# Will this change to a Trainium2 kernel pass its check?

The kernel runs 3 model parts in a row (nemotron, olmoe, olmo) on the 8 cores of one Trainium2 chip. It is written with Tile and Bass and kept as a source tree under src/, which a build step joins into one file. The check builds it, runs it in the instruction-level simulator with the race detector on, and compares the outputs with a reference. The source before the change passes.

## The change

~~~diff
--- a/src/common/gains.py
+++ b/src/common/gains.py
@@ -8,15 +8,15 @@
             rows += length // P
         assert rows <= P
         self.rows = rows
-    def plan(self, first, last):
+    def plan(self, first, built, last):
         return [
-            Buf("gain_rows", (self.rows, P), BF16, first, first),
+            Buf("gain_rows", (self.rows, P), BF16, first, built),
             Buf("gain16", (P, self.rows), BF16, first, last),
             Buf("gain32", (P, self.rows), F32, first, last),
         ]
     def load(self, p):
         for name, (row, n) in self.at.items():
-            p.nc.scalar.dma_start(out=p.arena["gain_rows"][row : row + n, :], in_=p.ins[name][:].rearrange("(j p) -> j p", p=P))
+            p.nc.gpsimd.dma_start(out=p.arena["gain_rows"][row : row + n, :], in_=p.ins[name][:].rearrange("(j p) -> j p", p=P))
     def build(self, p, bank):
         nc, a = p.nc, p.arena
         ps = a.psum(bank, (P, self.rows), BF16, "gains")
--- a/src/common/rope.py
+++ b/src/common/rope.py
@@ -3,7 +3,7 @@
     for k, src in enumerate((cos_src, sin_src)):
         for i, a in enumerate(range(0, rows, P)):
             n = min(P, rows - a)
-            p.nc.scalar.dma_start(out=raw[:n, k, i, 0], in_=src[a : a + n, :])
+            p.nc.gpsimd.dma_start(out=raw[:n, k, i, 0], in_=src[a : a + n, :])
 def build(p, rows, half, raw, cos_t, sin_t, bank):
     nc, arena = p.nc, p.arena
     ps = arena.psum(bank, (2 * half, 2, rows), raw.dtype, "rope_t")
--- a/src/common/stream.py
+++ b/src/common/stream.py
@@ -1,7 +1,11 @@
 from collections import deque
+from dataclasses import dataclass
+from concourse import mybir
 from src.common.arena import USABLE
 from src.common.types import BF16, BYTES, P
 PAD = 16
+IN_FLIGHT = 7 * 2**17
+SYNC = mybir.DependencyInfo(mybir.DependencyClass.Sync, mybir.DependencyReason.DATA)
 class Weights:
     def __init__(self, tile, run):
         self.tile, self.run = tile, run
@@ -10,45 +14,77 @@
         assert d + n <= self.run
         start = r * (self.run + PAD) + d
         return self.tile[:, j, start : start + n]
+@dataclass
+class Item:
+    name: str
+    src: object
+    shape: tuple
+    run: int
+    runs: int
+    parts: int
+    nbytes: int
+class Bytes:
+    def __init__(self, size):
+        self.free, self.clock = [(0, size, 0)], 0
+    def take(self, n):
+        best = None
+        for i, (lo, _, _) in enumerate(self.free):
+            end, since = lo, 0
+            for a, b, t in self.free[i:]:
+                if a != end or end >= lo + n:
+                    break
+                end, since = b, max(since, t)
+            if end >= lo + n and (best is None or since < best[0]):
+                best = (since, lo)
+        if best is None:
+            return None
+        lo, hi = best[1], best[1] + n
+        self.free = sorted(x for a, b, t in self.free for x in ((a, min(b, lo), t), (max(a, hi), b, t)) if x[0] < x[1])
+        return lo
+    def give(self, lo, hi):
+        self.clock += 1
+        self.free = sorted([*self.free, (lo, hi, self.clock)])
 class Stream:
-    def __init__(self, nc, arena):
-        self.nc, self.arena = nc, arena
+    def __init__(self, tc, arena):
+        self.tc, self.nc, self.arena = tc, tc.nc, arena
         self.base = -(-arena.top // 64) * 64
-        self.size = USABLE - self.base
-        self.pos = 0
-        self.waiting = deque()
-        self.live = {}
-        self.tiles = {}
+        self.bytes = Bytes(USABLE - self.base)
+        self.waiting, self.live, self.tiles = deque(), {}, {}
+        self.flying = deque()
     def load(self, name, src, shape, run=None, parts=1):
         run = run or shape[2]
         runs = shape[2] // run
         assert runs * run == shape[2] and (runs == 1 or parts == shape[1])
         row = shape[2] if runs == 1 else runs * (run + PAD)
         n = -(-shape[1] * row * BYTES[BF16] // 64) * 64
-        if self.pos + n > self.size:
-            self.pos = 0
-        assert n <= self.size, (name, n, self.size)
-        self.waiting.append((name, src, (*shape[:2], row), run, runs, parts, self.pos, self.pos + n))
-        self.pos += n
+        self.waiting.append(Item(name, src, (*shape[:2], row), run, runs, parts, n))
     def pump(self):
         while self.waiting:
-            name, src, shape, run, runs, parts, lo, hi = self.waiting[0]
-            if any(lo < b and a < hi for a, b in self.live.values()):
+            item = self.waiting[0]
+            lo = self.bytes.take(item.nbytes)
+            if lo is None:
                 return
             self.waiting.popleft()
-            self.live[name] = (lo, hi)
-            t = self.arena.raw(shape, BF16, self.base + lo, name)
-            self.tiles[name] = Weights(t, run)
-            step = shape[1] // parts
-            for a in range(0, shape[1], step):
-                if runs == 1:
-                    self.nc.sync.dma_start(out=t[:, a : a + step], in_=src[:, a : a + step])
-                else:
-                    dst = t[:, a].rearrange("p (r n) -> p r n", r=runs)[:, :, :run]
-                    self.nc.sync.dma_start(out=dst, in_=src[:, a].rearrange("p (r n) -> p r n", r=runs))
+            self.live[item.name] = (lo, lo + item.nbytes)
+            t = self.arena.raw(item.shape, BF16, self.base + lo, item.name)
+            self.tiles[item.name] = Weights(t, item.run)
+            step = item.shape[1] // item.parts
+            for a in range(0, item.shape[1] if item.src is not None else 0, step):
+                dst, src = t[:, a : a + step], item.src[:, a : a + step]
+                if item.runs > 1:
+                    dst = t[:, a].rearrange("p (r n) -> p r n", r=item.runs)[:, :, : item.run]
+                    src = item.src[:, a].rearrange("p (r n) -> p r n", r=item.runs)
+                self._start(dst, src, step * item.runs * item.run * BYTES[BF16] * P)
+    def _start(self, dst, src, nbytes):
+        load = self.nc.sync.dma_start(out=dst, in_=src)
+        while sum(n for _, n in self.flying) + nbytes > IN_FLIGHT and self.flying:
+            last, _ = self.flying.popleft()
+            if sum(n for _, n in self.flying) + nbytes <= IN_FLIGHT or not self.flying:
+                self.tc.add_manual_dep(load.ins, last.ins.name, SYNC, reason="bytes in flight")
+        self.flying.append((load, nbytes))
     def done(self, *names):
         for name in names:
-            del self.live[name]
+            self.bytes.give(*self.live.pop(name))
         self.pump()
     def __getitem__(self, name):
         assert name in self.live, f"{name} is not loaded"
--- a/src/nemotron/plan.py
+++ b/src/nemotron/plan.py
@@ -2,7 +2,7 @@
 from src.common.types import BF16, F32, P
 from src.nemotron import config as c
 STAGES = ["n_norm", "n_qkv", "n_attn", "n_out", "n_up", "n_down", "n_hand"]
-LATE = "e_out"
+LATE = "e_up"
 def block_bufs(b):
     n, t = b.n, b.tag
     norm, qkv, attn, out, up, down, hand = STAGES
@@ -27,26 +27,27 @@
         ("u", (P, c.TILES, n), F32, out, end),
         ("sq", (P, c.TILES, n), F32, out, out),
         ("ug", (P, c.TILES * b.wide), BF16, norm, up),
-        ("ugall", (P, 8, c.TILES * b.wide), BF16, out, end),
-        ("st", (1, 2 * n), F32, out, end),
-        ("stall", (8, 2 * n), F32, out, end),
-        ("mr", (P, 4, n), F32, up, end),
-        ("tmp0", (P, 3, n), F32, up, end),
-        ("tmp1", (P, 3, n), F32, up, end),
-        ("hid", (P, c.FT, n), BF16, up, end),
+        ("ugall", (P, 8, c.TILES * b.wide), BF16, out, up),
+        ("st", (1, 2 * n), F32, out, up),
+        ("stall", (8, 2 * n), F32, out, up),
+        ("mr", (P, 4, n), F32, up, down),
+        ("tmp0", (P, 3, n), F32, up, down),
+        ("tmp1", (P, 3, n), F32, up, down),
+        ("hid", (P, c.FT, n), BF16, up, down),
         ("part", (P, 8, c.TILES * n), BF16, down, end),
         ("recv", (P, 8, c.TILES * n), BF16, down, end),
         ("y", (P, c.TILES * n), BF16, hand, end),
     ]
     return [Buf(f"n_{name}{t}", shape, dtype, first, last.get(end_at, end_at)) for name, shape, dtype, first, end_at in table]
 BUFS = [
-    Buf("n_rope", (P, 2, 2, 2, c.ROPE_HALF), BF16, "n_norm", "n_norm"),
-    Buf("n_gbrow", (24, 256), BF16, "n_norm", "n_norm"),
-    Buf("n_gb", (P, 2, c.CH), F32, "n_norm", "n_norm"),
+    Buf("n_rope", (P, 2, 2, 2, c.ROPE_HALF), BF16, "n_norm", "n_qkv"),
+    Buf("n_scr", (c.B.n, c.D), BF16, "n_norm", "n_qkv"),
+    Buf("n_gbrow", (24, 256), BF16, "n_norm", "n_qkv"),
+    Buf("n_gb", (P, 2, c.CH), F32, "n_norm", "n_qkv"),
     Buf("n_cos", (64, c.T), BF16, "n_norm", "n_attn"),
     Buf("n_sin", (64, c.T), BF16, "n_norm", "n_attn"),
     Buf("n_pTBB", (64, c.HEADS, 64), BF16, "n_attn", "n_out"),
-    Buf("n_gw", (P, c.FT, 2), F32, "n_up", LATE),
+    Buf("n_gw", (P, c.FT, 2), F32, "n_up", "n_hand"),
     Buf("n_yallB", (P, 8, c.TILES * 64), BF16, "n_hand", LATE),
     Buf("n_out0", (P, c.D // 2), BF16, "n_hand", LATE),
     Buf("n_out1", (P, c.D // 2), BF16, "n_hand", LATE),
--- a/src/nemotron/prenorm.py
+++ b/src/nemotron/prenorm.py
@@ -6,30 +6,44 @@
     x = ins["nemotron_x"]
     for k in range(3):
         nc.sync.dma_start(out=a["n_xA"][:, 1024 * k : 1024 * (k + 1)], in_=x[: c.A.n, 1024 * k : 1024 * (k + 1)])
+    nc.sync.dma_start(out=a["n_xB"][:], in_=x[c.B.at :, :])
     for k, name in enumerate(("nemotron_g_a", "nemotron_b_a")):
         nc.scalar.dma_start(out=a["n_gbrow"][12 * k : 12 * (k + 1), :], in_=ins[name][:].rearrange("(a n) -> a n", n=256))
+def load_late(p):
+    nc, a, ins = p.nc, p.arena, p.ins
     rope.load(p, ins["nemotron_cos"], ins["nemotron_sin"], c.T, c.ROPE_HALF, a["n_rope"][:])
-    nc.sync.dma_start(out=a["n_xB"][:], in_=x[c.B.at :, :])
     for b in c.BLOCKS:
-        nc.gpsimd.dma_start(out=a[f"n_own{b.tag}"][:], in_=x[b.at : b.at + b.n, p.cols(c.COLS)])
+        nc.gpsimd.dma_start(out=a[f"n_own{b.tag}"][:], in_=ins["nemotron_x"][b.at : b.at + b.n, p.cols(c.COLS)])
 def gains(p, bank):
     nc, a = p.nc, p.arena
     ps = a.psum(bank, (P, 2, 24), BF16, "gb")
     for b in range(2):
         nc.tensor.transpose(ps[:, b], a["n_gbrow"][:, b::2], a["ident"][:24, :24])
     nc.vector.tensor_copy(a["n_gb"][:].rearrange("p k (a b) -> p k a b", b=2), ps[:].rearrange("p b (k a) -> p k a b", k=2))
-    ug = a["n_ugA"][:].rearrange("p (i t) -> p i t", i=c.TILES)
+def gains_behind(p):
+    ug = p.arena["n_ugA"][:].rearrange("p (i t) -> p i t", i=c.TILES)
     for k, name in enumerate(("nemotron_g_m", "nemotron_b_m")):
-        nc.vector.tensor_copy(ug[:, :, c.A.n + k], p.gains.bf16(p, name))
-def normalize(p, b):
-    nc, x, stat = p.nc, p.arena[f"n_x{b.tag}"], p.arena[f"n_stat{b.tag}"]
+        p.nc.vector.tensor_copy(ug[:, :, c.A.n + k], p.gains.bf16(p, name))
+def normalize_a(p):
+    nc, x, stat = p.nc, p.arena["n_xA"], p.arena["n_statA"]
     six = stat[:, 0:36].rearrange("p (n s) -> p n s", s=6)
     for i in range(6):
         nc.vector.bn_stats(six[:, i], x[:, 512 * i : 512 * (i + 1)])
     nc.vector.bn_aggr(stat[:, 60:62], six)
     norms.rsqrt(p, stat[:, 61:62], stat[:, 61:62], 1.0, c.EPS)
     nc.vector.tensor_scalar(x[:], x[:], stat[:, 60:61], stat[:, 61:62], ALU.subtract, ALU.mult)
-def turn(p, b, banks):
+def mean_b(p):
+    nc, x, stat, n = p.nc, p.arena["n_xB"], p.arena["n_statB"], c.B.n
+    scratch = p.arena["n_scr"][:]
+    nc.scalar.activation(scratch, x[:], ACT.Copy, accum_out=stat[:, 0:1])
+    nc.vector.tensor_scalar(stat[:, 60:61], stat[:, 0:1], 1.0 / c.D, None, ALU.mult)
+    nc.vector.tensor_scalar(stat[:, 1:2], stat[:, 0:1], -1.0 / c.D, None, ALU.mult)
+def normalize_b(p):
+    nc, x, stat = p.nc, p.arena["n_xB"], p.arena["n_statB"]
+    nc.scalar.activation(p.arena["n_scr"][:], x[:], ACT.Square, bias=stat[:, 1:2], accum_out=stat[:, 2:3])
+    norms.rsqrt(p, stat[:, 61:62], stat[:, 2:3], 1.0 / c.D, c.EPS)
+    nc.gpsimd.tensor_scalar(x[:], x[:], stat[:, 60:61], stat[:, 61:62], ALU.subtract, ALU.mult)
+def turn(p, b, banks, on_act):
     nc, a = p.nc, p.arena
     x, h = a[f"n_x{b.tag}"], a[f"n_h{b.tag}"]
     per = 8
@@ -41,10 +55,11 @@
         for j in range(per):
             i = k + j
             gain, bias = (a["n_gb"][:, k, i : i + 1] for k in range(2))
-            if i % 2 == 0:
+            if i % 2 >= on_act:
                 nc.vector.tensor_scalar(h[:, i], ps[:, j], gain, bias, ALU.mult, ALU.add)
             else:
                 nc.scalar.activation(h[:, i], ps[:, j], ACT.Identity, scale=gain, bias=bias)
+        yield
 def own_slice(p, b, bank):
     nc, a = p.nc, p.arena
     own, stat, mean, n = a[f"n_own{b.tag}"], a[f"n_stat{b.tag}"], a[f"n_meanb{b.tag}"], b.n
--- a/src/nemotron/qkv.py
+++ b/src/nemotron/qkv.py
@@ -7,16 +7,16 @@
     a, b = divmod(d, 2)
     tiles = [w[f"n_wq{k}"](a, c.COLS * b + P * i) for i in range(c.HEADS)] + [w[f"n_wk{k}"](a, c.HD * b)]
     return tiles, w[f"n_wv{k}"](a, c.HD * b)
-def multiply(p, b, banks):
-    nc, a, h = p.nc, p.arena, p.arena[f"n_h{b.tag}"]
-    qk = a.psum(banks[0], (P, c.HEADS + 1, b.n), F32, "qk")
-    v = a.psum(banks[1], (b.n, c.HD), F32, "v")
+def tiles(p, b, banks):
+    return p.arena.psum(banks[0], (P, c.HEADS + 1, b.n), F32, "qk"), p.arena.psum(banks[1], (b.n, c.HD), F32, "v")
+def multiply(p, b, qk, v):
+    nc, h = p.nc, p.arena[f"n_h{b.tag}"]
     for j in range(c.CH):
-        tiles, wv = weights(p, j)
+        stationary, wv = weights(p, j)
         ends = dict(first=j == 0, last=j == c.CH - 1)
-        matmul.wide(nc, [[qk[:, i] for i in range(c.HEADS + 1)]], ((t, h[:, j]) for t in tiles), **ends)
+        matmul.wide(nc, [[qk[:, i] for i in range(c.HEADS + 1)]], ((t, h[:, j]) for t in stationary), **ends)
         matmul.wide(nc, [[v[:]]], [(h[:, j], wv)], **ends)
-    return qk, v
+        yield
 def evacuate(p, b, qk, v):
     nc, a = p.nc, p.arena
     nc.vector.tensor_copy(a[f"n_qk{b.tag}"][:, :2], qk[:, :2])
--- a/src/olmo/attention.py
+++ b/src/olmo/attention.py
@@ -6,12 +6,13 @@
     return g, k, c.GROUP * c.HEADS * g + k
 def scores(p):
     nc, a = p.nc, p.arena
-    ps = a.psum(3, (P, 2, c.PAIRS), F32, "sT")
+    ps, kT = a.psum(3, (P, 2, c.PAIRS), F32, "sT"), p.stream["o_kT"]
     for h in range(c.HEADS):
         for b in range(c.B):
             j = h * c.B + b
             for part in range(2):
-                nc.tensor.matmul(ps[:, part, j : j + 1], a["o_kT"][:, cached(h, b)[2], part], a["o_qk"][:, 0, j : j + 1], start=True, stop=True)
+                nc.tensor.matmul(ps[:, part, j : j + 1], kT(cached(h, b)[2], P * part), a["o_qk"][:, 0, j : j + 1], start=True, stop=True)
+    p.stream.done("o_kT")
     nc.vector.tensor_copy(a["o_sT"][:], ps[:])
     s = a["o_s"]
     n = c.PAIRS
--- a/src/olmo/cache.py
+++ b/src/olmo/cache.py
@@ -5,6 +5,7 @@
 def turn_keys(p, banks):
     nc, a, w = p.nc, p.arena, p.stream
     n = c.GROUP * c.HEADS
+    kT = w["o_kT"].tile
     for g in range(GROUPS):
         raw = w[f"o_k{g}"]
         for k in range(0, n, 4):
@@ -12,7 +13,7 @@
             for d in range(4):
                 for part in range(2):
                     nc.tensor.transpose(ps[:, d, part], raw(k + d, P * part), a["ident"][:])
-            matmul.copy_out(nc, k // 4, a["o_kT"][:, n * g + k : n * g + k + 4], ps[:])
+            matmul.copy_out(nc, k // 4, kT[:, n * g + k : n * g + k + 4], ps[:].rearrange("p d c s -> p d (c s)"))
             if k + 4 < n:
                 yield
         w.done(f"o_k{g}")
--- a/src/olmo/constants.py
+++ b/src/olmo/constants.py
@@ -3,7 +3,7 @@
     nc, a, ins = p.nc, p.arena, p.ins
     for k, name in enumerate(("cos", "sin")):
         for h in range(2):
-            nc.scalar.dma_start(out=a["o_rc"][:, P * k + 64 * h : P * k + 64 * (h + 1)], in_=ins[f"olmo_{name}"][:, :])
+            nc.gpsimd.dma_start(out=a["o_rc"][:, P * k + 64 * h : P * k + 64 * (h + 1)], in_=ins[f"olmo_{name}"][:, :])
 def run(p, bank):
     nc, a = p.nc, p.arena
     raw = a["o_rc"]
--- a/src/olmo/plan.py
+++ b/src/olmo/plan.py
@@ -2,12 +2,11 @@
 from src.common.types import BF16, F32, P
 from src.olmo import config as c
 STAGES = ["o_cache", "o_qkv", "o_attn", "o_out", "o_up", "o_down", "o_end"]
-def bufs(begin, cache):
+def bufs(begin):
     return [
         Buf("o_turn", (P, 2), F32, begin, "e_norm"),
         Buf("o_rot", (P, P), BF16, begin, "o_qkv"),
         Buf("o_rc", (1, 4 * P), BF16, begin, "e_norm"),
-        Buf("o_kT", (P, c.PAIRS, 2, P), BF16, cache, "o_attn"),
         Buf("o_raw", (P, 6, c.B), F32, "o_qkv", "o_attn"),
         Buf("o_sq", (P, 4, c.B), F32, "o_qkv", "o_qkv"),
         Buf("o_st", (1, 2, c.HEADS, c.B), F32, "o_qkv", "o_attn"),
@@ -43,6 +42,8 @@
 def cache_load(p, what, g):
     src = p.ins[f"olmo_{what}_past"][c.GROUP * g : c.GROUP * (g + 1)].rearrange("b h (s c) e -> s (b h) (c e)", c=2)
     p.stream.load(f"o_{what}{g}", src, (P, c.GROUP * c.HEADS, 2 * P))
+def turned_keys(p):
+    p.stream.load("o_kT", None, (P, c.PAIRS, 2 * P))
 def qkv_loads(p):
     for n in "qkv":
         w = p.ins[f"olmo_w_{n}"][:, :].rearrange("(j p) n -> p j n", p=P)
--- a/src/olmoe/experts.py
+++ b/src/olmoe/experts.py
@@ -12,14 +12,16 @@
 def up(p, e):
     nc, a, w = p.nc, p.arena, p.stream
     x = a["e_ugall"][:].rearrange("p r (i t) -> p (r i) t", i=c.TILES)
-    wide = (P, c.FT, c.T)
     both = []
     for k, n in enumerate(("gate", "up")):
-        ps = a.psum(2 * (e % 2) + k, wide, F32, n)
+        ps = a.psum(2 * (e % 2) + k, (P, c.FT, c.T), F32, n)
         for f in range(c.FT):
             matmul.chain(nc, ps[:, f], ((w[f"e_{n}{e}"](j, P * f), x[:, j]) for j in range(c.CH)))
+        w.done(f"e_{n}{e}")
         both.append(ps)
-    w.done(f"e_gate{e}", f"e_up{e}")
+    return both
+def hidden(p, e, both):
+    nc, a, wide = p.nc, p.arena, (P, c.FT, c.T)
     t, r = a[f"e_t{e % 2}"], a["e_r2"]
     nc.vector.tensor_tensor(t[:, 0], both[0][:], r[:, 0:1].to_broadcast(wide), ALU.mult)
     nc.scalar.activation(t[:, 0], t[:, 0], ACT.Silu)
--- a/src/olmoe/prenorm.py
+++ b/src/olmoe/prenorm.py
@@ -3,7 +3,7 @@
 from src.olmoe import config as c
 def load(p):
     nc, a, ins = p.nc, p.arena, p.ins
-    nc.scalar.dma_start(out=a["e_gates"][:], in_=ins["olmoe_gates"][:, :])
+    nc.gpsimd.dma_start(out=a["e_gates"][:], in_=ins["olmoe_gates"][:, :])
     rope.load(p, ins["olmoe_cos"], ins["olmoe_sin"], c.T, c.HALF, a["e_rope"][:])
 def constants(p, banks):
     nc, a = p.nc, p.arena
--- a/src/schedule.py
+++ b/src/schedule.py
@@ -45,89 +45,104 @@
         e_plan.up_loads(p, e)
     for e in range(4):
         e_plan.down_loads(p, e)
+    o_plan.turned_keys(p)
     for g in range(cache.GROUPS):
         o_plan.cache_load(p, "k", g)
     o_plan.qkv_loads(p)
     for g in range(cache.GROUPS):
         o_plan.cache_load(p, "v", g)
     o_plan.rest_loads(p)
+def run_some(units, n):
+    for _ in range(n):
+        next(units, None)
+def run_all(units):
+    for _ in units:
+        pass
 def nemotron(p):
     n_prenorm.load(p)
-    p.gains.load(p)
-    e_prenorm.load(p)
-    constants.load(p)
     p.stream.pump()
     consts.build(p.nc, p.arena)
-    p.gains.build(p, 4)
+    n_prenorm.load_late(p)
+    p.gains.load(p)
+    n_prenorm.mean_b(p)
+    n_prenorm.normalize_a(p)
     n_prenorm.gains(p, 3)
-    n_prenorm.normalize(p, A)
-    n_prenorm.turn(p, A, (5, 6, 7))
-    qk, v = n_qkv.multiply(p, A, (0, 1))
-    n_prenorm.normalize(p, B)
+    turn_a, turn_b = n_prenorm.turn(p, A, (5, 6, 7), 1), n_prenorm.turn(p, B, (5, 6, 7), 2)
+    run_all(turn_a)
+    n_prenorm.normalize_b(p)
+    tiles_a = n_qkv.tiles(p, A, (0, 1))
+    multiply_a = n_qkv.multiply(p, A, *tiles_a)
+    run_some(multiply_a, 16)
+    run_all(turn_b)
     n_prenorm.tables(p, 2)
-    n_qkv.evacuate(p, A, qk, v)
-    n_prenorm.turn(p, B, (5, 6, 7))
+    run_all(multiply_a)
+    n_qkv.evacuate(p, A, *tiles_a)
     n_qkv.rotate(p, A, 2)
+    tiles_b = n_qkv.tiles(p, B, (4, 5))
+    multiply_b = n_qkv.multiply(p, B, *tiles_b)
+    run_some(multiply_b, 8)
     n_attention.scores(p, A, (None, 3))
-    qk, v = n_qkv.multiply(p, B, (0, 1))
+    n_attention.weights(p, A)
+    run_all(multiply_b)
     n_qkv.release(p)
-    n_attention.weights(p, A)
-    n_attention.mix(p, A, (4, None, 5))
-    n_qkv.evacuate(p, B, qk, v)
+    n_attention.mix(p, A, (6, None, 7))
+    n_qkv.evacuate(p, B, *tiles_b)
     n_qkv.rotate(p, B, 2)
-    n_attention.scores(p, B, (3, 6))
+    n_attention.scores(p, B, (3, 0))
     n_attention.weights(p, B)
-    n_prenorm.own_slice(p, A, 7)
-    n_attention.mix(p, B, (4, 0, 1))
+    n_prenorm.own_slice(p, A, 1)
+    n_attention.mix(p, B, (4, 5, 6))
     n_prenorm.own_slice(p, B, 7)
+    p.gains.build(p, 0)
+    n_prenorm.gains_behind(p)
     n_out.run(p, A, (2, 3, 5))
     n_out.run(p, B, (4, 6, 7))
     p.stream.done("n_wo")
-    tiles = n_ffn.up_tiles(p, A, (0, 1, 2))
-    run_all(n_ffn.up(p, A, tiles))
+    tiles_a = n_ffn.up_tiles(p, A, (0, 1, 2))
+    run_all(n_ffn.up(p, A, tiles_a))
     n_ffn.statistics(p, A, 3)
-    n_ffn.hidden(p, A, tiles, (2, 0, 1))
-    tiles = n_ffn.up_tiles(p, B, (0, 1))
-    down, up = n_ffn.down(p, A, (3, 4, 5, 6, 7, 2)), n_ffn.up(p, B, tiles)
+    n_ffn.hidden(p, A, tiles_a, (2, 0, 1))
+    tiles_b = n_ffn.up_tiles(p, B, (0, 1))
+    down, up = n_ffn.down(p, A, (3, 4, 5, 6, 7, 2)), n_ffn.up(p, B, tiles_b)
     for k in range(9):
         next(down)
         run_some(up, 0 if k < 1 else 3)
+    n_ffn.release(p, "up")
     run_all(down)
-    n_ffn.release(p, "up")
     n_ffn.statistics(p, B, 2)
+    n_ffn.hidden(p, B, tiles_b, (0, 1))
+    down = n_ffn.down(p, B, (4, 5, 6))
+    run_some(down, 9)
+    n_ffn.release(p, "down")
     n_handover.run(p, A, 3, "x1")
-    n_ffn.hidden(p, B, tiles, (0, 1))
-    run_all(n_ffn.down(p, B, (4, 5, 6)))
-    n_ffn.release(p, "down")
-def run_some(units, n):
-    for _ in range(n):
-        next(units)
-def run_all(units):
-    for _ in units:
-        pass
+    run_all(down)
 def olmoe(p):
     x1 = p.arena["x1"][:].rearrange("p r (i t) -> p (r i) t", i=3)
+    e_prenorm.load(p)
+    constants.load(p)
     e_prenorm.constants(p, (7, 0))
     constants.run(p, 1)
     e_prenorm.own_slice(p, x1)
     e_prenorm.run(p, x1)
     e_qkv.run(p)
-    n_handover.run(p, B, 5, "n_yallB")
     p.filler.run(4)
     e_attention.run(p)
-    p.filler.add(n_handover.output(p, B, "n_yallB", (2, 3)))
-    p.filler.run(4)
+    n_handover.run(p, B, 5, "n_yallB")
     e_out.run(p)
     p.nc.scalar.preload_act_table(ACT.Silu)
+    both = experts.up(p, 0)
     experts.statistics(p)
-    for e in range(4):
-        experts.up(p, e)
+    experts.hidden(p, 0, both)
+    p.filler.add(n_handover.output(p, B, "n_yallB", (6, 7)))
+    for e in range(1, 4):
+        both = experts.up(p, e)
+        experts.hidden(p, e, both)
+        p.filler.run(2)
     experts.down(p)
 def olmo(p):
+    e_handover.run(p)
     p.filler.add(cache.turn_keys(p, (4, 5)))
-    p.filler.run(8)
-    e_handover.run(p)
-    p.filler.run(8)
+    p.filler.run(12)
     o_qkv.run(p)
     p.filler.finish()
     o_attention.scores(p)
@@ -143,10 +158,10 @@
     nc = tc.nc
     first, last = STAGES[0], STAGES[-1]
     gains = Gains(n_config.GAINS + e_config.GAINS + o_config.GAINS)
-    bufs = consts.plan(first, last) + gains.plan(first, last) + n_plan.BUFS + e_plan.bufs("n_norm") + o_plan.bufs("n_norm", "e_hand") + SHARED
+    bufs = consts.plan(first, last) + gains.plan(first, "n_out", last) + n_plan.BUFS + e_plan.bufs("n_norm") + o_plan.bufs("n_norm") + SHARED
     arena = Arena(tc, stack, bufs, STAGES)
-    p = Program(tc, nc, ins, outs, arena, Stream(nc, arena), Filler(), gains)
-    print("arena", arena.top, "ring", p.stream.size)
+    p = Program(tc, nc, ins, outs, arena, Stream(tc, arena), Filler(), gains)
+    print("arena", arena.top)
     pid = nc.gpsimd.partition_id()
     p.cols = lambda n: bass.ds(pid * n, n)
     nc.scalar.preload_act_table_set("natural_log_exp_and_others")
~~~

## Review

The diff shortens lifetimes in src/nemotron/plan.py (for A, hid, mr and tmp to n_down), lengthens that of gain_rows to n_out, and moves calls in src/schedule.py. The first question, which follows from the schedule hunk: in what stage order do the calls run, and who else owns arena bytes in those stages?

~~~text
$ cat -n src/schedule.py | sed -n '1,80p'
1	import concourse.bass as bass
2	from src.common import consts
3	from src.common.arena import Arena, Buf
4	from src.common.filler import Filler
5	from src.common.gains import Gains
6	from src.common.program import Program
7	from src.common.stream import Stream
8	from src.common.types import ACT, BF16, P
9	from src.nemotron import attention as n_attention
10	from src.nemotron import ffn as n_ffn
11	from src.nemotron import handover as n_handover
12	from src.nemotron import out_proj as n_out
13	from src.nemotron import plan as n_plan
14	from src.nemotron import prenorm as n_prenorm
15	from src.nemotron import qkv as n_qkv
16	from src.nemotron import config as n_config
17	from src.nemotron.config import A, B
18	from src.olmo import attention as o_attention
19	from src.olmo import cache
20	from src.olmo import config as o_config
21	from src.olmo import constants
22	from src.olmo import ffn as o_ffn
23	from src.olmo import finish
24	from src.olmo import out_proj as o_out
25	from src.olmo import plan as o_plan
26	from src.olmo import qkv as o_qkv
27	from src.olmoe import attention as e_attention
28	from src.olmoe import config as e_config
29	from src.olmoe import experts
30	from src.olmoe import handover as e_handover
31	from src.olmoe import out_proj as e_out
32	from src.olmoe import plan as e_plan
33	from src.olmoe import prenorm as e_prenorm
34	from src.olmoe import qkv as e_qkv
35	STAGES = n_plan.STAGES + e_plan.STAGES + o_plan.STAGES
36	SHARED = [
37	    Buf("x1", (P, 8, 3 * P), BF16, "n_hand", "e_out"),
38	    Buf("x2", (P, 8, 2 * 48), BF16, "e_hand", "o_out"),
39	]
40	def loads(p):
41	    n_plan.attention_loads(p)
42	    n_plan.ffn_loads(p)
43	    e_plan.attention_loads(p)
44	    for e in range(4):
45	        e_plan.up_loads(p, e)
46	    for e in range(4):
47	        e_plan.down_loads(p, e)
48	    for g in range(cache.GROUPS):
49	        o_plan.cache_load(p, "k", g)
50	    o_plan.qkv_loads(p)
51	    for g in range(cache.GROUPS):
52	        o_plan.cache_load(p, "v", g)
53	    o_plan.rest_loads(p)
54	def nemotron(p):
55	    n_prenorm.load(p)
56	    p.gains.load(p)
57	    e_prenorm.load(p)
58	    constants.load(p)
59	    p.stream.pump()
60	    consts.build(p.nc, p.arena)
61	    p.gains.build(p, 4)
62	    n_prenorm.gains(p, 3)
63	    n_prenorm.normalize(p, A)
64	    n_prenorm.turn(p, A, (5, 6, 7))
65	    qk, v = n_qkv.multiply(p, A, (0, 1))
66	    n_prenorm.normalize(p, B)
67	    n_prenorm.tables(p, 2)
68	    n_qkv.evacuate(p, A, qk, v)
69	    n_prenorm.turn(p, B, (5, 6, 7))
70	    n_qkv.rotate(p, A, 2)
71	    n_attention.scores(p, A, (None, 3))
72	    qk, v = n_qkv.multiply(p, B, (0, 1))
73	    n_qkv.release(p)
74	    n_attention.weights(p, A)
75	    n_attention.mix(p, A, (4, None, 5))
76	    n_qkv.evacuate(p, B, qk, v)
77	    n_qkv.rotate(p, B, 2)
78	    n_attention.scores(p, B, (3, 6))
79	    n_attention.weights(p, B)
80	    n_prenorm.own_slice(p, A, 7)
~~~

Line 35 joins the stages of the nemotron, olmoe and olmo plans in order, and lines 36 to 39 hold x1 from n_hand to e_out. The olmoe owners were not shown. The schedule imports Arena from src.common.arena: how does it place buffers, what do the first and last stages mean, and does it order reuse or bank reuse?

~~~text
$ cat -n src/common/arena.py | sed -n '1,80p'
1	from dataclasses import dataclass
2	from src.common.types import BANK, BYTES
3	USABLE = 207 * 1024
4	@dataclass(frozen=True)
5	class Buf:
6	    name: str
7	    shape: tuple
8	    dtype: object
9	    first: str
10	    last: str
11	    @property
12	    def nbytes(self):
13	        n = BYTES[self.dtype]
14	        for d in self.shape[1:]:
15	            n *= d
16	        return -(-n // 32) * 32
17	def solve(bufs, stages):
18	    at = {s: i for i, s in enumerate(stages)}
19	    placed, offsets = [], {}
20	    for b in sorted(bufs, key=lambda b: -b.nbytes):
21	        lo, hi = at[b.first], at[b.last]
22	        assert lo <= hi, b
23	        rivals = sorted((o, n) for o, n, l, h in placed if l <= hi and lo <= h)
24	        pos = 0
25	        for o, n in rivals:
26	            if pos + b.nbytes <= o:
27	                break
28	            pos = max(pos, o + n)
29	        placed.append((pos, b.nbytes, lo, hi))
30	        assert b.name not in offsets, b.name
31	        offsets[b.name] = pos
32	    return offsets, max(o + n for o, n, _, _ in placed)
33	class Arena:
34	    def __init__(self, tc, stack, bufs, stages):
35	        self.bufs = {b.name: b for b in bufs}
36	        self.offsets, self.top = solve(bufs, stages)
37	        self.pool = stack.enter_context(tc.sbuf_pool(name="arena", bufs=1))
38	        self.banks = stack.enter_context(tc.psum_pool(name="banks", bufs=1))
39	        self.tiles, self.count = {}, 0
40	    def __getitem__(self, name):
41	        if name not in self.tiles:
42	            b = self.bufs[name]
43	            self.tiles[name] = self.pool.tile(list(b.shape), b.dtype, name=name, offset=self.offsets[name])
44	        return self.tiles[name]
45	    def raw(self, shape, dtype, offset, name):
46	        return self.pool.tile(list(shape), dtype, name=name, offset=offset)
47	    def psum(self, bank, shape, dtype, name="ps"):
48	        assert 0 <= bank and bank * BANK < 8 * BANK
49	        self.count += 1
50	        return self.banks.tile(list(shape), dtype, name=f"{name}_{self.count}", offset=bank * BANK)
~~~

Arena lines 20 to 30 let buffers share bytes when their inclusive stage ranges are disjoint; lines 40 to 44 take a planned tile from the pool at its first use, raw (45 and 46) takes one at each call, and the lines read so far show no ordering of reuse. From the hunk in src/nemotron/plan.py: which bounds do the blocks A and B have?

~~~text
$ cat -n src/nemotron/plan.py | sed -n '1,75p'
1	from src.common.arena import Buf
2	from src.common.types import BF16, F32, P
3	from src.nemotron import config as c
4	STAGES = ["n_norm", "n_qkv", "n_attn", "n_out", "n_up", "n_down", "n_hand"]
5	LATE = "e_out"
6	def block_bufs(b):
7	    n, t = b.n, b.tag
8	    norm, qkv, attn, out, up, down, hand = STAGES
9	    end = hand if t == "A" else LATE
10	    last = {s: s if t == "A" else (STAGES + [LATE])[i + 1] for i, s in enumerate(STAGES)}
11	    table = [
12	        ("x", (n, c.D), BF16, norm, norm),
13	        ("stat", (n, 64), F32, norm, attn),
14	        ("own", (n, c.COLS), BF16, norm, attn),
15	        ("meanb", (P, n), F32, norm, end),
16	        ("xc", (P, c.TILES, n), F32, norm, out),
17	        ("h", (P, c.CH, n), BF16, norm, qkv),
18	        ("qk", (P, c.HEADS + 1, n), BF16, qkv, attn),
19	        ("turn", (64, c.HEADS + 1, n), F32, qkv, attn),
20	        ("v", (n, c.HD), BF16, qkv, attn),
21	        ("s", (n, c.HEADS, b.at + n), F32, attn, attn),
22	        ("p", (n, c.HEADS, b.at + n), BF16, attn, attn),
23	        ("sm", (n, 32), F32, attn, attn),
24	        ("pT", (P, c.HEADS, n), BF16, attn, attn),
25	        ("mix", (P, c.HEADS * n), BF16, attn, out),
26	        ("mixall", (P, 8, c.HEADS * n), BF16, attn, out),
27	        ("u", (P, c.TILES, n), F32, out, end),
28	        ("sq", (P, c.TILES, n), F32, out, out),
29	        ("ug", (P, c.TILES * b.wide), BF16, norm, up),
30	        ("ugall", (P, 8, c.TILES * b.wide), BF16, out, end),
31	        ("st", (1, 2 * n), F32, out, end),
32	        ("stall", (8, 2 * n), F32, out, end),
33	        ("mr", (P, 4, n), F32, up, end),
34	        ("tmp0", (P, 3, n), F32, up, end),
35	        ("tmp1", (P, 3, n), F32, up, end),
36	        ("hid", (P, c.FT, n), BF16, up, end),
37	        ("part", (P, 8, c.TILES * n), BF16, down, end),
38	        ("recv", (P, 8, c.TILES * n), BF16, down, end),
39	        ("y", (P, c.TILES * n), BF16, hand, end),
40	    ]
41	    return [Buf(f"n_{name}{t}", shape, dtype, first, last.get(end_at, end_at)) for name, shape, dtype, first, end_at in table]
42	BUFS = [
43	    Buf("n_rope", (P, 2, 2, 2, c.ROPE_HALF), BF16, "n_norm", "n_norm"),
44	    Buf("n_gbrow", (24, 256), BF16, "n_norm", "n_norm"),
45	    Buf("n_gb", (P, 2, c.CH), F32, "n_norm", "n_norm"),
46	    Buf("n_cos", (64, c.T), BF16, "n_norm", "n_attn"),
47	    Buf("n_sin", (64, c.T), BF16, "n_norm", "n_attn"),
48	    Buf("n_pTBB", (64, c.HEADS, 64), BF16, "n_attn", "n_out"),
49	    Buf("n_gw", (P, c.FT, 2), F32, "n_up", LATE),
50	    Buf("n_yallB", (P, 8, c.TILES * 64), BF16, "n_hand", LATE),
51	    Buf("n_out0", (P, c.D // 2), BF16, "n_hand", LATE),
52	    Buf("n_out1", (P, c.D // 2), BF16, "n_hand", LATE),
53	] + [x for b in c.BLOCKS for x in block_bufs(b)]
54	PARTS = 6
55	STEP = c.CH // PARTS
56	UP_STEP = 3
57	DOWN_ORDER = (6, 7, 8, 0, 1, 2, 3, 4, 5)
58	def attention_loads(p):
59	    s, ins = p.stream, p.ins
60	    for k in range(PARTS):
61	        for n, cols in (("q", c.COLS), ("k", c.HD), ("v", c.HD)):
62	            w = ins[f"nemotron_w_{n}"][:, :].rearrange("(a p b) n -> p a (b n)", p=P, b=2)
63	            s.load(f"n_w{n}{k}", w[:, 2 * k : 2 * k + 2], (P, 2, 2 * cols), run=256 if n == "q" else None, parts=2 if n == "q" else 1)
64	    s.load("n_wo", ins["nemotron_w_o"][:, :].rearrange("(j p) n -> p j n", p=P), (P, c.CH, c.COLS), parts=3)
65	def ffn_loads(p):
66	    s, ins = p.stream, p.ins
67	    up = ins["nemotron_w_up"][:, :].rearrange("(j p) n -> p j n", p=P)
68	    for k in range(0, c.CH, UP_STEP):
69	        s.load(f"n_wup{k // UP_STEP}", up[:, k : k + UP_STEP, :], (P, UP_STEP, c.FF), run=384, parts=UP_STEP)
70	    down = ins["nemotron_w_down"][:, :].rearrange("(j p) n -> p j n", p=P)
71	    for k in DOWN_ORDER:
72	        s.load(f"n_wdn{k}", down[:, k : k + 1, :], (P, 1, c.D), run=256, parts=1)
~~~

Plan line 9 ends the tiles marked end at n_hand for A and at LATE for B, and line 10 moves B's other ends one stage later; by the hunk hid, mr and tmp now end at n_down for A and n_hand for B, while ugall, st and stall end at n_up or n_down. Last uses were not shown. From schedule's n_ffn import: where does the feed-forward code last use these tiles?

~~~text
$ cat -n src/nemotron/ffn.py | sed -n '1,80p'
1	from src.common import exchange, matmul, norms
2	from src.common.types import ACT, ALU, F32, P
3	from src.nemotron import config as c
4	from src.nemotron.plan import DOWN_ORDER, UP_STEP
5	def statistics(p, b, bank):
6	    nc, a = p.nc, p.arena
7	    ps = a.psum(bank, (P, 2, b.n), F32, "sums")
8	    nc.tensor.matmul(ps[:].rearrange("p k t -> p (k t)"), a["ones32"][:8, :], a[f"n_stall{b.tag}"][:], start=True, stop=True)
9	    m = a[f"n_mr{b.tag}"]
10	    nc.vector.tensor_scalar(m[:, 0], ps[:, 0], 1.0 / c.D, None, ALU.mult)
11	    nc.vector.tensor_tensor(m[:, 3], m[:, 0], m[:, 0], ALU.mult)
12	    nc.vector.scalar_tensor_tensor(m[:, 2], ps[:, 1], 1.0 / c.D, m[:, 3], ALU.mult, ALU.subtract)
13	    nc.vector.tensor_scalar(m[:, 2], m[:, 2], 0.0, None, ALU.max)
14	    norms.rsqrt(p, m[:, 1], m[:, 2], 1.0, c.EPS)
15	def up_tiles(p, b, banks):
16	    per = 3 if b is c.A else 5
17	    return [p.arena.psum(banks[k], (P, min(per, c.FT - per * k), b.wide), F32, "up") for k in range(-(-c.FT // per))]
18	def up(p, b, tiles):
19	    nc, a, w = p.nc, p.arena, p.stream
20	    x = a[f"n_ugall{b.tag}"][:].rearrange("p r (i t) -> p (r i) t", i=c.TILES)
21	    outs = [[t[:, i] for i in range(t.shape[1])] for t in tiles]
22	    for j in range(c.CH):
23	        wj = w[f"n_wup{j // UP_STEP}"]
24	        matmul.wide(nc, outs, ((wj(j % UP_STEP, P * f), x[:, j]) for f in range(c.FT)), j == 0, j == c.CH - 1)
25	        yield
26	def hidden(p, b, tiles, order):
27	    nc, a = p.nc, p.arena
28	    mean, rstd, gw = a[f"n_mr{b.tag}"][:, 0], a[f"n_mr{b.tag}"][:, 1], a["n_gw"]
29	    per = tiles[0].shape[1]
30	    for turn, k in enumerate(order):
31	        ps = tiles[k]
32	        f0, n = per * k, ps.shape[1]
33	        if b is c.A:
34	            nc.vector.tensor_copy(gw[:, f0 : f0 + n], ps[:, :, b.n :])
35	        for i in range(0, n, 3):
36	            m = min(3, n - i)
37	            t = a[f"n_tmp{turn % 2}{b.tag}"][:, :m]
38	            for d in range(m):
39	                f = f0 + i + d
40	                nc.vector.scalar_tensor_tensor(t[:, d], mean, gw[:, f, 0:1], ps[:, i + d, : b.n], ALU.mult, ALU.subtract, reverse1=True)
41	            nc.vector.tensor_tensor(t, t, rstd.unsqueeze(1).to_broadcast((P, m, b.n)), ALU.mult)
42	            for d in range(m):
43	                f = f0 + i + d
44	                nc.scalar.activation(t[:, d], t[:, d], ACT.Relu, bias=gw[:, f, 1:2])
45	            nc.gpsimd.tensor_tensor(a[f"n_hid{b.tag}"][:, f0 + i : f0 + i + m], t, t, ALU.mult)
46	def down(p, b, banks):
47	    nc, a, w = p.nc, p.arena, p.stream
48	    per = 512 // b.n
49	    tiles = [a.psum(bank, (P, per, b.n), F32, "down") for bank in banks]
50	    outs = [[t[:, i] for i in range(per)] for t in tiles]
51	    assert per * len(banks) == 8 * c.TILES
52	    for k in DOWN_ORDER:
53	        wk, hid = w[f"n_wdn{k}"], a[f"n_hid{b.tag}"][:, k]
54	        terms = ((wk(0, P * i), hid) for i in range(8 * c.TILES))
55	        matmul.wide(nc, outs, terms, k == DOWN_ORDER[0], k == DOWN_ORDER[-1])
56	        yield
57	    part = a[f"n_part{b.tag}"][:].rearrange("p s f -> p (s f)")
58	    for i, t in enumerate(tiles):
59	        matmul.copy_out(nc, i, part[:, 512 * i : 512 * (i + 1)], t[:].rearrange("p i t -> p (i t)"))
60	    exchange.scatter(p.tc, a[f"n_recv{b.tag}"][:], a[f"n_part{b.tag}"][:], stream=b.stream)
61	def release(p, what):
62	    if what == "up":
63	        p.stream.done(*(f"n_wup{k}" for k in range(c.CH // UP_STEP)))
64	    else:
65	        p.stream.done(*(f"n_wdn{k}" for k in DOWN_ORDER))
~~~

Plan lines 37 to 39 keep part, recv and y until the end stage, and the schedule hunk moves both handovers; the previous plan lines did not show who writes them. From schedule's n_handover import: which tiles and banks does the handover touch, and does it read mr, hid or tmp?

~~~text
$ cat -n src/nemotron/handover.py | sed -n '1,60p'
1	from src.common import exchange
2	from src.common.types import ACT, ALU, BF16, F32, P
3	from src.nemotron import config as c
4	def run(p, b, bank, dst):
5	    nc, a, t = p.nc, p.arena, b.tag
6	    ps = a.psum(bank, (P, c.TILES, b.n), F32, "ysum")
7	    for r in range(8):
8	        nc.tensor.matmul(ps[:].rearrange("p i t -> p (i t)"), a["ident"][:], a[f"n_recv{t}"][:, r], start=r == 0, stop=r == 7)
9	    u = a[f"n_u{t}"]
10	    nc.vector.tensor_tensor(u[:], u[:], a[f"n_meanb{t}"][:].unsqueeze(1).to_broadcast((P, c.TILES, b.n)), ALU.add)
11	    y = a[f"n_y{t}"]
12	    nc.vector.tensor_tensor(y[:].rearrange("p (i t) -> p i t", i=c.TILES), ps[:], u[:], ALU.add)
13	    exchange.gather(p.tc, (a[dst][:], y[:], exchange.SLOTS), stream=b.stream)
14	def output(p, b, src, banks):
15	    nc, a = p.nc, p.arena
16	    y = a[src][:].rearrange("p r (i t) -> p (r i) t", i=c.TILES)
17	    half = c.D // 2
18	    for k in range(2):
19	        out = a[f"n_out{k}"][: b.n]
20	        for q in range(2):
21	            ps = a.psum(banks[q % len(banks)], (b.n, 6, P), BF16, "out")
22	            for i in range(6):
23	                nc.tensor.transpose(ps[:, i], y[:, 12 * k + 6 * q + i], a["ident"][:])
24	            nc.scalar.activation(out[:, 768 * q : 768 * (q + 1)], ps[:].rearrange("p i t -> p (i t)"), ACT.Copy)
25	            if q == 0:
26	                yield
27	        nc.scalar.dma_start(out=p.outs[0][b.at : b.at + b.n, half * k : half * (k + 1)], in_=out)
28	        yield
~~~

Ffn lines 9, 20, 28, 37 and 53 show mr, ugall, tmp and hid read in statistics, up, hidden and down, and handover lines 4 to 13 use recv, u, meanb and y but not mr, hid or tmp. Scatter and gather likely write peers' SBUF. From those calls: what orders a peer's write against the receiver's old tile at those bytes?

~~~text
$ cat -n src/common/exchange.py | sed -n '1,80p'
1	from src.common.types import CORES
2	GROUPS = [list(range(CORES))]
3	SLOTS = "R p f -> S p R f"
4	ROWS = "R p f -> S (R p) f"
5	SCATTER = "R p S f -> S p R f"
6	def _send(tc, kind, messages, stream):
7	    with tc.collective(replica_groups=GROUPS, shared_outs=[m[0] for m in messages], sems=len(messages), stream=stream) as cc:
8	        waits = []
9	        for sem, (dst, src, pattern) in zip(cc.sems, messages):
10	            waits.append((sem, cc.remote_dma_broadcast_einops(dst, src, remote_sem=sem, **{kind: pattern}), dst))
11	        for sem, inc, dst in waits:
12	            cc.wait_inc(sem, inc, acquire=[dst])
13	def gather(tc, *messages, stream=None):
14	    _send(tc, "repeat", messages, stream)
15	def scatter(tc, dst, src, stream=None):
16	    _send(tc, "rearrange", [(dst, src, SCATTER)], stream)
~~~

Exchange lines 6 to 12 open a collective with shared outputs, a stream and one semaphore per message, then acquire the destination, so the receiver's guard lies inside the collective itself, which those lines did not show. From lines 7 and 12: where are the collective, its entry barrier and its streams defined or described?

~~~text
$ grep -rnE 'def collective|shared_outs|[Cc]ollective.*stream|stream.*[Cc]ollective|def wait_inc' lib/concourse
(library or docs, not printed)
~~~

The prenorm hunk now writes only some columns of n_statB and delays the gains: what do turn, own_slice and tables read of stat, own, rope and gains?

~~~text
$ cat -n src/nemotron/prenorm.py | sed -n '32,85p'
32	def turn(p, b, banks):
33	    nc, a = p.nc, p.arena
34	    x, h = a[f"n_x{b.tag}"], a[f"n_h{b.tag}"]
35	    per = 8
36	    for k in range(0, c.CH, per):
37	        ps = a.psum(banks[(k // per) % len(banks)], (P, per, b.n), BF16, "hT")
38	        for j in range(per):
39	            at = 256 * ((k + j) // 2) + (k + j) % 2
40	            nc.tensor.transpose(ps[:, j], x[:, at : at + 255 : 2], a["ident"][: b.n, : b.n])
41	        for j in range(per):
42	            i = k + j
43	            gain, bias = (a["n_gb"][:, k, i : i + 1] for k in range(2))
44	            if i % 2 == 0:
45	                nc.vector.tensor_scalar(h[:, i], ps[:, j], gain, bias, ALU.mult, ALU.add)
46	            else:
47	                nc.scalar.activation(h[:, i], ps[:, j], ACT.Identity, scale=gain, bias=bias)
48	def own_slice(p, b, bank):
49	    nc, a = p.nc, p.arena
50	    own, stat, mean, n = a[f"n_own{b.tag}"], a[f"n_stat{b.tag}"], a[f"n_meanb{b.tag}"], b.n
51	    mb = a.psum(bank, (P, n), F32, "meanb")
52	    nc.tensor.matmul(mb[:], stat[:, 60:61].to_broadcast((n, P)), a["ident32"][:n, :n], start=True, stop=True)
53	    nc.vector.tensor_copy(mean[:], mb[:])
54	    ps = a.psum(bank, (P, c.TILES, n), BF16, "ownT")
55	    for i in range(c.TILES):
56	        nc.tensor.transpose(ps[:, i], own[:, P * i : P * (i + 1)], a["ident"][:n, :n])
57	    nc.vector.tensor_tensor(a[f"n_xc{b.tag}"][:], ps[:], mean[:].unsqueeze(1).to_broadcast((P, c.TILES, n)), ALU.subtract)
58	def tables(p, bank):
59	    a = p.arena
60	    rope.build(p, c.T, c.ROPE_HALF, a["n_rope"][:], a["n_cos"][:], a["n_sin"][:], bank)
~~~

The experts hunk splits hidden from up, and the schedule hunk holds expert 0's two PSUM tiles across experts.statistics: on which banks do statistics, up and down lie, and which arena tiles do they use?

~~~text
$ cat -n src/olmoe/experts.py | sed -n '1,70p'
1	from src.common import exchange, matmul, norms
2	from src.common.types import ACT, ALU, BF16, F32, P
3	from src.olmoe import config as c
4	def statistics(p):
5	    nc, a = p.nc, p.arena
6	    ps = a.psum(4, (P, c.T), F32, "ss2")
7	    nc.tensor.matmul(ps[:], a["ones32"][:8, :], a["e_st2all"][:], start=True, stop=True)
8	    r = a["e_r2"]
9	    norms.rsqrt(p, r[:, 0], ps[:], 1.0 / c.D, c.EPS)
10	    wide = (P, c.EXPERTS, c.T)
11	    nc.vector.tensor_tensor(r[:, 1:], a["e_gateb"][:], r[:, 0:1].to_broadcast(wide), ALU.mult)
12	def up(p, e):
13	    nc, a, w = p.nc, p.arena, p.stream
14	    x = a["e_ugall"][:].rearrange("p r (i t) -> p (r i) t", i=c.TILES)
15	    wide = (P, c.FT, c.T)
16	    both = []
17	    for k, n in enumerate(("gate", "up")):
18	        ps = a.psum(2 * (e % 2) + k, wide, F32, n)
19	        for f in range(c.FT):
20	            matmul.chain(nc, ps[:, f], ((w[f"e_{n}{e}"](j, P * f), x[:, j]) for j in range(c.CH)))
21	        both.append(ps)
22	    w.done(f"e_gate{e}", f"e_up{e}")
23	    t, r = a[f"e_t{e % 2}"], a["e_r2"]
24	    nc.vector.tensor_tensor(t[:, 0], both[0][:], r[:, 0:1].to_broadcast(wide), ALU.mult)
25	    nc.scalar.activation(t[:, 0], t[:, 0], ACT.Silu)
26	    nc.vector.tensor_tensor(t[:, 1], both[1][:], r[:, 1 + e : 2 + e].to_broadcast(wide), ALU.mult)
27	    nc.vector.tensor_tensor(a["e_hid"][:, c.FT * e : c.FT * (e + 1)], t[:, 0], t[:, 1], ALU.mult)
28	def down(p):
29	    nc, a, w = p.nc, p.arena, p.stream
30	    part = a["e_part"][:].rearrange("p s (i t) -> p s i t", i=c.TILES)
31	    pairs = [(e, k) for e in range(c.EXPERTS) for k in range(c.FT)]
32	    turn = 0
33	    for i in range(c.TILES):
34	        for s in range(0, 8, 4):
35	            ps = a.psum(4 + turn % 2, (P, 4, c.T), F32, "down")
36	            for d in range(4):
37	                at = P * ((s + d) * c.TILES + i)
38	                matmul.chain(nc, ps[:, d], ((w[f"e_down{e}"](k, at), a["e_hid"][:, c.FT * e + k]) for e, k in pairs))
39	            matmul.copy_out(nc, turn, part[:, s : s + 4, i], ps[:])
40	            turn += 1
41	    w.done(*(f"e_down{e}" for e in range(c.EXPERTS)))
42	    exchange.scatter(p.tc, a["e_recv"][:], a["e_part"][:])
~~~

Prenorm line 52 reads stat column 60, which mean_b writes, and own_slice and tables read no gains; experts line 6 puts statistics on bank 4, clear of expert 0's banks 0 and 1. The schedule hunk moves filler work and the exchanges: where in src/olmoe is filler run, and which modules exchange, release, or take a stream?

~~~text
$ grep -rnE 'filler|exchange\.(gather|scatter)|\.done\(|handover\.|stream=|gains\.(bf16|f32|build)|gain_rows|gain16|gain32|e_gateb|e_gates|o_rc|"(e_ugall|e_part|e_recv|e_hid|e_t)|STAGES =' src/olmoe
src/olmoe/experts.py:11:    nc.vector.tensor_tensor(r[:, 1:], a["e_gateb"][:], r[:, 0:1].to_broadcast(wide), ALU.mult)
src/olmoe/experts.py:14:    x = a["e_ugall"][:].rearrange("p r (i t) -> p (r i) t", i=c.TILES)
src/olmoe/experts.py:22:    w.done(f"e_gate{e}", f"e_up{e}")
src/olmoe/experts.py:23:    t, r = a[f"e_t{e % 2}"], a["e_r2"]
src/olmoe/experts.py:27:    nc.vector.tensor_tensor(a["e_hid"][:, c.FT * e : c.FT * (e + 1)], t[:, 0], t[:, 1], ALU.mult)
src/olmoe/experts.py:30:    part = a["e_part"][:].rearrange("p s (i t) -> p s i t", i=c.TILES)
src/olmoe/experts.py:38:                matmul.chain(nc, ps[:, d], ((w[f"e_down{e}"](k, at), a["e_hid"][:, c.FT * e + k]) for e, k in pairs))
src/olmoe/experts.py:41:    w.done(*(f"e_down{e}" for e in range(c.EXPERTS)))
src/olmoe/experts.py:42:    exchange.scatter(p.tc, a["e_recv"][:], a["e_part"][:])
src/olmoe/handover.py:9:        nc.tensor.matmul(ps[:], a["ident"][:], a["e_recv"][:, r], start=r == 0, stop=r == 7)
src/olmoe/handover.py:14:        exchange.gather(p.tc, (a[dst][:], a[mine][:], exchange.SLOTS), stream=stream)
src/olmoe/config.py:26:    "olmoe_gates": (None, ALL),
src/olmoe/plan.py:4:STAGES = ["e_norm", "e_qkv", "e_attn", "e_out", "e_up", "e_down", "e_hand"]
src/olmoe/plan.py:10:        Buf("e_gates", (P, c.EXPERTS), BF16, begin, "e_norm"),
src/olmoe/plan.py:11:        Buf("e_gateb", (P, c.EXPERTS, c.T), F32, begin, "e_up"),
src/olmoe/plan.py:34:        Buf("e_ugall", (P, 8, c.TILES * c.T), BF16, "e_out", "e_up"),
src/olmoe/plan.py:39:        Buf("e_t0", (P, 2, c.FT, c.T), F32, "e_up", "e_up"),
src/olmoe/plan.py:40:        Buf("e_t1", (P, 2, c.FT, c.T), F32, "e_up", "e_up"),
src/olmoe/plan.py:41:        Buf("e_hid", (P, c.EXPERTS * c.FT, c.T), BF16, "e_up", "e_down"),
src/olmoe/plan.py:42:        Buf("e_part", (P, 8, c.TILES * c.T), BF16, "e_down", "e_hand"),
src/olmoe/plan.py:43:        Buf("e_recv", (P, 8, c.TILES * c.T), BF16, "e_down", "e_hand"),
src/olmoe/attention.py:28:    exchange.gather(p.tc, (a["e_mixall"][:], a["e_mix"][:], exchange.SLOTS))
src/olmoe/out_proj.py:10:    w.done("e_wo")
src/olmoe/out_proj.py:14:        nc.vector.tensor_scalar(ug[:, i], x[:, i], p.gains.f32(p, "olmoe_g_m")[:, i : i + 1], None, ALU.mult)
src/olmoe/out_proj.py:21:    exchange.gather(p.tc, (a["e_ugall"][:], a["e_ug"][:], exchange.SLOTS), sums)
src/olmoe/qkv.py:17:    exchange.gather(p.tc, (a["e_stall"][:], a["e_st"][:], exchange.ROWS))
src/olmoe/qkv.py:22:        g = p.gains.f32(p, "olmoe_g_qn" if i < 2 else "olmoe_g_kn")[:, i % 2 : i % 2 + 1]
src/olmoe/qkv.py:25:    w.done("e_wq", "e_wk", "e_wv")
src/olmoe/prenorm.py:6:    nc.scalar.dma_start(out=a["e_gates"][:], in_=ins["olmoe_gates"][:, :])
src/olmoe/prenorm.py:13:        nc.tensor.matmul(ps[:, e], a["e_gates"][:, e : e + 1].to_broadcast((P, P)), a["ident"][:], start=True, stop=True)
src/olmoe/prenorm.py:14:    nc.vector.tensor_copy(a["e_gateb"][:], ps[:])
src/olmoe/prenorm.py:21:        g = p.gains.bf16(p, "olmoe_g_a")[:, k : k + 4].unsqueeze(2).to_broadcast(wide)
~~~

Gains.plan in the diff ends gain_rows at n_out while gains.build now runs after the B mixing: what do load, build and the gain getters read, and on which engines?

~~~text
$ cat -n src/common/gains.py | sed -n '1,40p'
1	from src.common.arena import Buf
2	from src.common.types import BF16, F32, P
3	class Gains:
4	    def __init__(self, vectors):
5	        self.at, rows = {}, 0
6	        for name, length in vectors:
7	            self.at[name] = (rows, length // P)
8	            rows += length // P
9	        assert rows <= P
10	        self.rows = rows
11	    def plan(self, first, last):
12	        return [
13	            Buf("gain_rows", (self.rows, P), BF16, first, first),
14	            Buf("gain16", (P, self.rows), BF16, first, last),
15	            Buf("gain32", (P, self.rows), F32, first, last),
16	        ]
17	    def load(self, p):
18	        for name, (row, n) in self.at.items():
19	            p.nc.scalar.dma_start(out=p.arena["gain_rows"][row : row + n, :], in_=p.ins[name][:].rearrange("(j p) -> j p", p=P))
20	    def build(self, p, bank):
21	        nc, a = p.nc, p.arena
22	        ps = a.psum(bank, (P, self.rows), BF16, "gains")
23	        nc.tensor.transpose(ps[:], a["gain_rows"][:], a["ident"][: self.rows, : self.rows])
24	        nc.vector.tensor_copy(a["gain16"][:], ps[:])
25	        nc.vector.tensor_copy(a["gain32"][:], ps[:])
26	    def f32(self, p, name):
27	        row, n = self.at[name]
28	        return p.arena["gain32"][:, row : row + n]
29	    def bf16(self, p, name):
30	        row, n = self.at[name]
31	        return p.arena["gain16"][:, row : row + n]
~~~

Gains lines 20 to 25 read gain_rows and write gain16 and gain32 only in build, which now follows both mixes; e_ugall ends at e_up, as the late tiles now do, and e_part begins at e_down, beyond them. From the schedule hunk's interleaving: which nemotron lines read gains, take banks, or exchange, before build or while multiply_b holds banks 4 and 5?

~~~text
$ grep -rnE '^def |psum\(|gains|exchange\.|banks|n_ug|n_stall|n_gb|preload|\.done\(' src/nemotron
src/nemotron/handover.py:4:def run(p, b, bank, dst):
src/nemotron/handover.py:6:    ps = a.psum(bank, (P, c.TILES, b.n), F32, "ysum")
src/nemotron/handover.py:13:    exchange.gather(p.tc, (a[dst][:], y[:], exchange.SLOTS), stream=b.stream)
src/nemotron/handover.py:14:def output(p, b, src, banks):
src/nemotron/handover.py:21:            ps = a.psum(banks[q % len(banks)], (b.n, 6, P), BF16, "out")
src/nemotron/plan.py:6:def block_bufs(b):
src/nemotron/plan.py:44:    Buf("n_gbrow", (24, 256), BF16, "n_norm", "n_norm"),
src/nemotron/plan.py:45:    Buf("n_gb", (P, 2, c.CH), F32, "n_norm", "n_norm"),
src/nemotron/plan.py:58:def attention_loads(p):
src/nemotron/plan.py:65:def ffn_loads(p):
src/nemotron/attention.py:5:def scores(p, b, banks):
src/nemotron/attention.py:9:        ps = a.psum(banks[0], (b.n, G, P), F32, "sBA")
src/nemotron/attention.py:13:    ps = a.psum(banks[1], (b.n, G, b.n), F32, "s" + b.tag)
src/nemotron/attention.py:18:def weights(p, b):
src/nemotron/attention.py:20:def mix(p, b, banks):
src/nemotron/attention.py:24:    t = a.psum(banks[0], (P, G, n), BF16, "pT")
src/nemotron/attention.py:29:        t = a.psum(banks[1], (n, G, n), BF16, "pTB")
src/nemotron/attention.py:33:    m = a.psum(banks[2], (P, G, n), F32, "mix")
src/nemotron/attention.py:39:    exchange.gather(p.tc, (a[f"n_mixall{b.tag}"][:], out[:], exchange.SLOTS), stream=b.stream)
src/nemotron/ffn.py:5:def statistics(p, b, bank):
src/nemotron/ffn.py:7:    ps = a.psum(bank, (P, 2, b.n), F32, "sums")
src/nemotron/ffn.py:8:    nc.tensor.matmul(ps[:].rearrange("p k t -> p (k t)"), a["ones32"][:8, :], a[f"n_stall{b.tag}"][:], start=True, stop=True)
src/nemotron/ffn.py:15:def up_tiles(p, b, banks):
src/nemotron/ffn.py:17:    return [p.arena.psum(banks[k], (P, min(per, c.FT - per * k), b.wide), F32, "up") for k in range(-(-c.FT // per))]
src/nemotron/ffn.py:18:def up(p, b, tiles):
src/nemotron/ffn.py:20:    x = a[f"n_ugall{b.tag}"][:].rearrange("p r (i t) -> p (r i) t", i=c.TILES)
src/nemotron/ffn.py:26:def hidden(p, b, tiles, order):
src/nemotron/ffn.py:46:def down(p, b, banks):
src/nemotron/ffn.py:49:    tiles = [a.psum(bank, (P, per, b.n), F32, "down") for bank in banks]
src/nemotron/ffn.py:51:    assert per * len(banks) == 8 * c.TILES
src/nemotron/ffn.py:60:    exchange.scatter(p.tc, a[f"n_recv{b.tag}"][:], a[f"n_part{b.tag}"][:], stream=b.stream)
src/nemotron/ffn.py:61:def release(p, what):
src/nemotron/ffn.py:63:        p.stream.done(*(f"n_wup{k}" for k in range(c.CH // UP_STEP)))
src/nemotron/ffn.py:65:        p.stream.done(*(f"n_wdn{k}" for k in DOWN_ORDER))
src/nemotron/out_proj.py:4:def run(p, b, banks):
src/nemotron/out_proj.py:7:    gain = p.gains.f32(p, "nemotron_g_m")
src/nemotron/out_proj.py:9:    ug = a[f"n_ug{t}"][:].rearrange("p (i t) -> p i t", i=c.TILES)
src/nemotron/out_proj.py:11:        ps = a.psum(banks[i % 2], (P, b.n), F32, "y")
src/nemotron/out_proj.py:16:    st = a.psum(banks[2], (1, 2, b.n), F32, "st")
src/nemotron/out_proj.py:20:    sums = (a[f"n_stall{t}"][:], a[f"n_st{t}"][:], exchange.ROWS)
(65 lines in all)
~~~

The grep showed the mix banks and out_proj line 7 reading gains, which follows build in the new order; the displayed part showed no earlier gain reader, but 65 lines were cut at 40. Held banks do not collide: 4 and 5 for multiply_b, 0 and 1 for expert 0. The stream's fit and the collective's barrier were not read. What does the check return?

## Verdict

1. The change shortens some arena lifetimes and lengthens others, delays gains.build and the B handover, interleaves B's QKV multiply with A's attention, moves loads to gpsimd, and replaces the ring by an allocator with an in-flight limit.
2. Arena lines 20 to 30 share bytes by inclusive stages. mr, tmp and hid are read in statistics, hidden and down (ffn 9, 28, 37, 53), not in handover 4 to 13. B's ends move one stage later (plan 10), so hidB reaches n_hand, where x1 opens. ugallB and stallB are read before handover A. Late tiles end at e_up, and output's four units finish within six filler steps; e_part opens at e_down.
3. gain_rows lasts to n_out. build (gains 20 to 25) comes after both mixes and before out_proj line 7. Own_slice reads stat column 60, which mean_b writes.
4. PSUM: multiply_b holds 4 and 5 while A uses 3, then 6 and 7. Expert 0 holds 0 and 1 while statistics takes 4. Handover A takes 3 while B's down holds 4 to 6.
5. Peer writes: exchange line 7 declares shared outputs. The barrier inside was not read, so this stays open; the order of collectives is the same on each core.
6. Weightiest risk: the allocator may fragment and leave a weight unloaded, or stall. Loads remain first-in first-out, and each manual wait names an earlier load. The fit was not computed and stays open, judged likely to hold.

Forecast: passes.

## The check

~~~text
tile_stack_nemotron_olmoe_olmo.py: 39 modules, 1465 lines
Relative error of output 0 in the simulator: 5.197e-03
Relative error of output 1 in the simulator: 5.930e-03
Relative error of output 2 in the simulator: 7.759e-03
1 passed
~~~

## What the pass rests on

The check passed, so the allocator fit and the peers' barrier, both left open, held in that run. The new order keeps multiply_b's PSUM tiles open across scores A, where bank 3 is used. From arena lines 42 to 50, which place tiles at fixed offsets: what does Tile do when a new tile overlaps one still in use?

~~~text
$ grep -rnE 'offset=.*overlap|overlap.*(offset|release)|waiting for tile slot|implicit.*release|releas.*overlap|used after release|after.*(its|been) release' lib/concourse
(library or docs, not printed)
~~~

The docs pages describe Tile's pools: which pages and lines tell how a tile at a given offset waits for an earlier tile, and what happens when the earlier tile is read later in program order?

~~~text
$ grep -rnE 'overlap|offset=|deadlock|tile slot' docs
(library or docs, not printed)
~~~

The docs grep pointed to docs/trainium-docs/programming-models/02-tile.md lines 48 to 65, on SBUF and PSUM tiles placed by hand with offset=: a first write waits for the last use of tiles written earlier on the same bytes. What happens when the older tile is read, or written again, after the newer overlapping tile's first write?

~~~text
$ cat -n docs/trainium-docs/programming-models/02-tile.md | sed -n '44,72p'
(library or docs, not printed)
~~~

From the grep over src/nemotron, scores takes banks[0] at line 9 and banks[1] at line 13, and mix takes three banks: for block A, does scores write banks[1] while multiply_b's accumulation into v is unfinished?

~~~text
$ cat -n src/nemotron/attention.py | sed -n '1,40p'
1	from src.common import exchange, softmax
2	from src.common.types import ALU, BF16, F32, P
3	from src.nemotron import config as c
4	G = c.HEADS
5	def scores(p, b, banks):
6	    nc, a = p.nc, p.arena
7	    s, q = a[f"n_s{b.tag}"], a[f"n_qk{b.tag}"]
8	    if b is c.B:
9	        ps = a.psum(banks[0], (b.n, G, P), F32, "sBA")
10	        for h in range(G):
11	            nc.tensor.matmul(ps[:, h], q[:, h], a["n_qkA"][:, G], start=True, stop=True)
12	        nc.vector.tensor_copy(s[:, :, :P], ps[:])
13	    ps = a.psum(banks[1], (b.n, G, b.n), F32, "s" + b.tag)
14	    for h in range(G):
15	        nc.tensor.matmul(ps[:, h], q[:, h], q[:, G], start=True, stop=True)
16	    mask = a["causal"][: b.n, : b.n].unsqueeze(1).to_broadcast((b.n, G, b.n))
17	    nc.vector.tensor_tensor(s[:, :, b.at :], ps[:], mask, ALU.add)
18	def weights(p, b):
19	    softmax.rows(p, p.arena[f"n_s{b.tag}"], p.arena[f"n_p{b.tag}"], G, c.SCALE, p.arena[f"n_sm{b.tag}"], b.n)
20	def mix(p, b, banks):
21	    nc, a, n = p.nc, p.arena, b.n
22	    probs, ident = a[f"n_p{b.tag}"], a["ident"][:n, :n]
23	    turned = a[f"n_pT{b.tag}"]
24	    t = a.psum(banks[0], (P, G, n), BF16, "pT")
25	    for h in range(G):
26	        nc.tensor.transpose(t[:, h], probs[:, h, :P], ident)
27	    nc.vector.tensor_copy(turned[:], t[:])
28	    if b is c.B:
29	        t = a.psum(banks[1], (n, G, n), BF16, "pTB")
30	        for h in range(G):
31	            nc.tensor.transpose(t[:, h], probs[:, h, P:], ident)
32	        nc.vector.tensor_copy(a["n_pTBB"][:], t[:])
33	    m = a.psum(banks[2], (P, G, n), F32, "mix")
34	    nc.tensor.matmul(m[:], a["n_vA"][:], turned[:], start=True, stop=b is c.A)
35	    if b is c.B:
36	        nc.tensor.matmul(m[:], a["n_vB"][:], a["n_pTBB"][:], start=False, stop=True)
37	    out = a[f"n_mix{b.tag}"]
38	    nc.vector.tensor_copy(out[:], m[:].rearrange("p h t -> p (h t)"))
39	    exchange.gather(p.tc, (a[f"n_mixall{b.tag}"][:], out[:], exchange.SLOTS), stream=b.stream)
~~~

By page 02-tile.md, where SBUF or PSUM tiles are placed with offset=, the first write to one is held until every tile written earlier on its bytes is used for the last time. Attention lines 13 to 15 show that scores writes banks[1]; by the schedule, scores A writes bank 3 between the first 8 and the last 16 units of multiply_b. With v on bank 3, does the build refuse the cycle?

The new schedule opens B's qk and v tiles, runs 8 of 24 multiply units, then runs scores A on bank 3 before the rest. Banks 4 and 5 keep B's unfinished sums clear of it. With v on bank 3, the first write of the sA tile waits for v's last use in evacuate B, while the remaining v matmuls are traced later, behind the scores matmul on the tensor engine, and evacuate B, which reads v, after them. That is a cycle of waits, which Tile's scheduler should find at the build.

~~~diff
--- a/src/schedule.py
+++ b/src/schedule.py
@@ -78,7 +78,7 @@
     run_all(multiply_a)
     n_qkv.evacuate(p, A, *tiles_a)
     n_qkv.rotate(p, A, 2)
-    tiles_b = n_qkv.tiles(p, B, (4, 5))
+    tiles_b = n_qkv.tiles(p, B, (4, 3))
     multiply_b = n_qkv.multiply(p, B, *tiles_b)
     run_some(multiply_b, 8)
     n_attention.scores(p, A, (None, 3))
~~~

Likely a deadlock at the build: Tile's scheduler should report a tile slot of bank 3 wanted by the sA scores tile (attention.py line 13 to 15) and still held by the v tile of block B. The cores should never run.

~~~text
tile_stack_nemotron_olmoe_olmo.py: 39 modules, 1465 lines
E   concourse.bass_interp.DeadlockException: Deadlock detected!
E   Tile sA_14_583 (needed by I-584, InstMatmult from src/nemotron/attention.py:15) is waiting for a slot of tag 'offset=6144 bytes=2048 bufs=1 align_bytes=32' of pool 'banks' (bufs=1); all of that tag's slots are held by v_13_541.
E   Tile e_wq_681 (needed by I-682, InstDMACopy from src/common/stream.py:79) is waiting for a slot of tag 'offset=57856 bytes=8192 bufs=1 align_bytes=32' of pool 'arena' (bufs=1); live tiles on the bytes of that tag's free slots: n_wk2_131, n_wq2_128.
E   If the tiles on a line above must be live at the same time, raise bufs= for their tag or give some of them another tag.
E   If tiles on the same bytes must be live at the same time, give one of them other bytes, for example with offset= or a larger ring window.
Core 0 deadlocked waiting for tile slot sA_14_583 (space=PSUM, bytes=262144, tag=Some("offset=6144 bytes=2048 bufs=1 align_bytes=32_banks_98")) in I-584
Core 0 deadlocked waiting for tile slot e_wq_681 (space=SB, bytes=1048576, tag=Some("offset=57856 bytes=8192 bufs=1 align_bytes=32_arena_95")) in I-682
(cores stuck: [0]; every core's waits and its program are in check.log)
1 failed
~~~

## Why

In src/schedule.py the changed kernel opens B's qk and v tiles on banks 4 and 5, runs 8 units of multiply_b, then scores and weights of A, then the remaining units. Scores A writes its sA tile on bank 3, apart from v's unfinished sums. With v moved to bank 3, Tile's scheduler reported a deadlock at the build: sA, needed by the matmul of attention.py line 15, waited for a slot held by v. That run isolates this bank choice; the arena lifetimes, the delayed gains build, the moved B handover, the stream allocator and its in-flight limit were covered by the pass but not isolated. In these runs, the build held where scores A wrote no bank of a v tile with matmuls or reads still to come, and failed where both shared one.

Read before the verdict: src/schedule.py:1-80, src/common/arena.py:1-80, src/nemotron/plan.py:1-75, src/nemotron/ffn.py:1-80, src/nemotron/handover.py:1-60, src/common/exchange.py:1-80, src/nemotron/prenorm.py:32-85, src/olmoe/experts.py:1-70, src/common/gains.py:1-40.
